# Will this change to a Trainium2 kernel pass its check?

The kernel runs 3 model parts in a row (tinyllama, hgrn, minicpm2) on the 8 cores of one Trainium2 chip. It is written with Tile and Bass and kept as a source tree under src/, which a build step joins into one file. The check builds it, runs it in the instruction-level simulator with the race detector on, and compares the outputs with a reference. The source before the change passes.

## The change

~~~diff
--- a/src/schedule.py
+++ b/src/schedule.py
@@ -92,10 +92,10 @@
     h_weights.bias(cx, h.p)
     m_weights.rotary(cx, m.p)
     run(ins[1])
+    run(ins[2])
     t.vectors.turn()
     h_weights.forget_bias(cx, h)
     m_weights.shape_rotary(cx, m.p)
-    run(ins[2])
     run(outs[0])
     h_gates.join_columns(cx, h)
     run(outs[1])
@@ -148,6 +148,8 @@
     run(keys)
     m_warm.warm_up(cx, m, 16)
     m_project.project(cx, m)
+    t_out.send_rows(cx, t, m.xall)
+    h_out.send_rows(cx, h, range(3))
     m_warm.warm_up(cx, m, 4)
     m_scores.scores(cx, m)
     m_warm.warm_up(cx, m, 10)
@@ -155,8 +157,6 @@
     m_warm.warm_up(cx, m, 16, "v3")
     m_output.output(cx, m)
     m_warm.warm_up(cx, m, 14, "v3")
-    t_out.send_rows(cx, t, m.mixall)
-    h_out.send_rows(cx, h, range(3))
 def decode_hidden(cx, h, m):
     m_ffn.ffn_in(cx, m)
     m_warm.warm_up(cx, m, 12, "wgu3")
--- a/src/states.py
+++ b/src/states.py
@@ -40,6 +40,6 @@
         *(gate(h.x1all, 0), h_wd),
         *(sent("x1_22"), k3, v3),
         *(sent("x3"), wo3, wgu3),
-        *(sent("mix3"), wd3),
+        *(sent("x13"), wd3),
     ]
 
~~~

## Review

The change moves run(ins[2]) before t.vectors.turn(), calls both send_rows earlier, that of t_out with m.xall instead of m.mixall, and gates wd3 on x13 instead of mix3. Which calls surround the moved lines in src/schedule.py from line 80 on?

~~~text
$ cat -n src/schedule.py | sed -n '81,160p'
81	    keep_warm(cx, 3, "wo")
82	    step(x1s[0], attends[2])
83	    keep_warm(cx, 3, "wo")
84	    run(x1s[0], attends[2], outputs[2])
85	    keep_warm(cx, 4, "w_gate")
86	    step(x1s[1])
87	    t_in.join_columns(cx, t)
88	    weave(ins[0], x1s[1], pause(5), x1s[2])
89	    step(ins[1])
90	    t_out.pad(cx, t)
91	    t.vectors.load(t.vectors.cleared)
92	    h_weights.bias(cx, h.p)
93	    m_weights.rotary(cx, m.p)
94	    run(ins[1])
95	    t.vectors.turn()
96	    h_weights.forget_bias(cx, h)
97	    m_weights.shape_rotary(cx, m.p)
98	    run(ins[2])
99	    run(outs[0])
100	    h_gates.join_columns(cx, h)
101	    run(outs[1])
102	    weave(outs[2], pause(1), t.ends[0])
103	    run(t.ends[1])
104	def keep_warm(cx, count, name="w_q"):
105	    w, here = cx.stream.get(name)
106	    warm(cx, count, w[:].rearrange("p k n -> p (k n)")[:, 0:512], here)
107	def recurrence(cx, t, h):
108	    three = range(3)
109	    h.glu_done, h.trail_free = t.glu_done, [t.down[2]]
110	    gates, h.x1s = ([f(cx, h, i) for i in three] for f in (h_gates.gates, h_output.finish))
111	    keep_warm(cx, 6, "yuf")
112	    step(gates[0])
113	    h_output.residual(cx, h, 0)
114	    h_output.residual(cx, h, 1)
115	    run(gates[0])
116	    h_output.send(cx, h, 0)
117	    step(t.ends[2])
118	    weave(gates[1], pause(5), t.ends[2])
119	    h.flow_free = t.y0[2]
120	    h_output.residual(cx, h, 2)
121	    h_output.send(cx, h, 1)
122	    keep_warm(cx, 6, "yuf")
123	    step(h.x1s[0])
124	    weave(gates[2], pause(1), h.x1s[0])
125	    h_output.send(cx, h, 2)
126	    keep_warm(cx, 6, "wo2")
127	def recurrence_feed_forward(cx, t, h):
128	    ins = [h_in.ffn_in(cx, h, i) for i in range(3)]
129	    out = lambda i, slot, *before: h_out.ffn_out(cx, h, i, slot, *cx.exchange.ends(*before))
130	    weave(ins[0], pause(1), h.x1s[1])
131	    step(h.x1s[2])
132	    weave(out(0, 0, "part"), h.x1s[2])
133	    run(ins[1])
134	    run(out(1, 1, "part"))
135	    run(ins[2])
136	    run(out(2, 0, "half0"))
137	    cx.stream.free("h_wd", cx.pe.now())
138	def decode_attention(cx, t, h, m):
139	    keys = m_cache.turn_keys(cx, m)
140	    for _ in range(5):
141	        step(keys)
142	    for i in (2, 0, 1):
143	        h_out.finish(cx, h, i)
144	    m.y1, m.early_free, m.hidden_free = h.y1[2], [h.x1[2]], cx.pe.now()
145	    m_entry.entry(cx, m)
146	    m_project.clear_queries(cx, m)
147	    m_ffn.shape_spread(cx, m)
148	    run(keys)
149	    m_warm.warm_up(cx, m, 16)
150	    m_project.project(cx, m)
151	    m_warm.warm_up(cx, m, 4)
152	    m_scores.scores(cx, m)
153	    m_warm.warm_up(cx, m, 10)
154	    m_values.values(cx, m)
155	    m_warm.warm_up(cx, m, 16, "v3")
156	    m_output.output(cx, m)
157	    m_warm.warm_up(cx, m, 14, "v3")
158	    t_out.send_rows(cx, t, m.mixall)
159	    h_out.send_rows(cx, h, range(3))
160	def decode_hidden(cx, h, m):
~~~

The change also replaces the mark mix3 by x13 in src/states.py. How does that file use these names?

~~~text
$ cat -n src/states.py | sed -n '1,60p'
1	from types import SimpleNamespace
2	from src.common.consts import Consts
3	from src.common.stream import Gate, Stream
4	from src.common.vectors import Vectors, own_rows
5	from src.hgrn import plan as h_plan, weights as h_weights
6	from src.minicpm2 import plan as m_plan, weights as m_weights
7	from src.tinyllama import output as t_output, plan as t_plan, weights as t_weights
8	def states(cx):
9	    t, h, m = SimpleNamespace(), SimpleNamespace(), SimpleNamespace()
10	    ti, hi, mi = cx.inputs("tinyllama"), cx.inputs("hgrn"), cx.inputs("minicpm2")
11	    cx.consts = Consts(cx)
12	    names, pieces = own_rows(h_weights.vectors(hi) + m_weights.vectors(mi))
13	    t.vectors = h.vectors = m.vectors = Vectors(cx, "late", names, pieces, cx.nc.gpsimd)
14	    t.own = Vectors(cx, "own_g", ["g", "g+"], t_weights.own_pieces(cx, ti), cx.nc.gpsimd, step=2, shuffle=t_output.own_order)
15	    t.gains = Vectors(cx, "gains", range(16), t_weights.gain_pieces(ti), cx.nc.scalar, step=16, area="parts", at=0)
16	    t.mixed, t.x1all, t.y0T, h.mixed, h.x1all, h.parts = {}, {}, {}, {}, {}, {}
17	    cx.stream = Stream(cx, order_of_loads(cx, t, h, ti, hi, mi))
18	    t.p = t_plan.plan(cx)
19	    h.p = h_plan.plan(cx, t.p)
20	    m.p = m_plan.plan(cx, h.p)
21	    for s, names in (
22	        (t, "x_read r hT projected turned v qkT p_read pT_read attended mixT x1 x1_turned hid parts down y0"),
23	        (h, "prepared s res clear x1 x1_turned hid y1"),
24	    ):
25	        for n in names.split():
26	            setattr(s, n, {})
27	    t.glu_done, t.next = None, h.p
28	    h.y0T, h.y0, h.trailed, h.done, h.gate_free = t.y0T, t.y0, [None, None], [None, None], [None, None]
29	    m.keys, h.rows, t.rows = {}, [], []
30	    return t, h, m
31	def order_of_loads(cx, t, h, ti, hi, mi):
32	    sent = lambda name: Gate(lambda: next(iter(cx.exchange.ends(name)), None))
33	    gate = lambda marks, i: Gate(lambda: marks.get(i))
34	    first, down = (lambda v: (v[:-3], v[-3:]))(t_weights.loads(cx, ti))
35	    yu_half, yuf, wo2, h_wgu, h_wd = h_weights.loads(hi)
36	    k3, wqkv3, v3, wo3, wgu3, wd3 = m_weights.loads(mi, lambda: t.x1.get(2))
37	    return [
38	        *first,
39	        *(gate(t.mixed, 2), yu_half, yuf, *down, wo2, h_wgu, wqkv3),
40	        *(gate(h.x1all, 0), h_wd),
41	        *(sent("x1_22"), k3, v3),
42	        *(sent("x3"), wo3, wgu3),
43	        *(sent("mix3"), wd3),
44	    ]
~~~

The diff names mixall, xall, the two send_rows functions and the marks mix3 and x13. Where in src/ do these names and the function turn stand?

~~~text
$ grep -rnE 'mixall|\bxall|send_rows|mix3|x13|def turn|turn\(' src
src/states.py:43:        *(sent("mix3"), wd3),
src/minicpm2/output.py:8:    x = p.mixall
src/minicpm2/output.py:10:    m = cx.pe.tick(chain(cx, bank.f[0:N, 0:OWN], [(x[:, k // GROUPS, N * (k % GROUPS) : N * (k % GROUPS) + N], w[:, k, :]) for k in range(8 * GROUPS)], {0: [*free, here, s.mixall]}))
src/minicpm2/output.py:18:    s.x1all = cx.exchange.gather("x13", p.xall[1][:], p.xm[1][:], end, stat)
src/minicpm2/values.py:11:    bank, m = turn(cx, blocks, new)
src/minicpm2/values.py:34:    s.mixall = cx.exchange.gather("mix3", p.mixall[:], p.mix[:].rearrange("p g i c -> p (g i c)"), end)
src/minicpm2/project.py:12:    x = p.xall[0]
src/minicpm2/project.py:13:    joined = join_halves(cx, x[:], N, N, s.xall)
src/minicpm2/project.py:14:    r = gathered_root(cx, p.cols[0:N, 0:3], x[:], 8, D, N, s.xall)
src/minicpm2/project.py:17:    m = cx.pe.tick(chain(cx, bank.f[0:N, 0:QKV], [(t, w[:, k, :]) for k, t in enumerate(operand(x))], {0: [*free, here, s.xall], 8: [joined]}))
src/minicpm2/project.py:23:    bank, m = turn(cx, [(lambda h, a=a: h[:, N * a : N * a + N], p.rot[:, a].rearrange("p c e -> p (c e)")) for a in range(GROUPS + 1)], end)
src/minicpm2/plan.py:10:    p.xall = [tile("entry", f"xall3_{i}", [128, 8, 50], at=800 * i) for i in range(2)]
src/minicpm2/plan.py:11:    p.mixall = tile("entry", "mixall3", [64, 8, ROWS], at=1600)
src/minicpm2/plan.py:19:    p.mix = tile("early", "mix3", [64, GROUPS, PAIRS, 2])
src/minicpm2/ffn.py:11:    x = p.xall[1]
src/minicpm2/ffn.py:30:    bank, m = turn(cx, blocks, end)
src/minicpm2/cache.py:6:def turn_keys(cx, s):
src/minicpm2/cache.py:11:        bank, m = turn(cx, blocks, here)
src/minicpm2/entry.py:24:    s.xall = cx.exchange.gather("x3", p.xall[0][:], p.xm[0][:], end, stat)
src/schedule.py:40:    t.gains.turn()
src/schedule.py:75:    t.own.turn()
src/schedule.py:95:    t.vectors.turn()
src/schedule.py:158:    t_out.send_rows(cx, t, m.mixall)
src/schedule.py:159:    h_out.send_rows(cx, h, range(3))
src/common/vectors.py:20:    def turn(self):
src/common/pipes.py:15:def blocks_in_turn(cx, blocks, tiles, cut, waits, then):
src/common/pipes.py:24:def turn(cx, blocks, *after):
src/common/pipes.py:33:def turn_out(cx, x, width, out, gains, *after):
src/common/pipes.py:36:    bank, mark = turn(cx, [(lambda h, b=b, w=w: h[0:w, n * b : n * b + n], x[:, 128 * b : 128 * b + w]) for b, w in enumerate(widths)], *after)
src/tinyllama/ffn_out.py:34:def send_rows(cx, s, *after):
src/tinyllama/project.py:29:    bank, m = turn(cx, [(lambda h, b=b: h[:, T * b : T * b + T], flat[:, 128 * b : 128 * b + 128]) for b in range(3)], end)
src/tinyllama/entry.py:11:        bank, m = turn(cx, [(lambda h, k=k: h[:, 128 * k : 128 * k + 128], x[:, k0 + k :: STEP]) for k in range(8)], here)
src/hgrn/ffn_out.py:16:def send_rows(cx, s, tiles, *after):
src/hgrn/gates.py:31:    for n, m in enumerate(blocks_in_turn(cx, blocks, operand(x), 8, waits, [joined])):
src/hgrn/ffn_in.py:21:    for n, m in enumerate(blocks_in_turn(cx, blocks, operand(x), 8, waits, [joined])):
~~~

The grep showed send_rows in tinyllama/ffn_out.py and hgrn/ffn_out.py, and the marks x13 and mix3 as names of gathers. What does the first send_rows read, wait for and send?

~~~text
$ cat -n src/tinyllama/ffn_out.py | sed -n '1,60p'
1	from src.common.norm import squares
2	from src.common.pipes import turn_out
3	from src.common.reduce import add_parts, groups_of, send_partial
4	from src.common.types import ALU, F32
5	from src.tinyllama.config import HALF, NEXT, NEXT_D, OWN, REST, T, WHOLE
6	def pad(cx, s):
7	    pool, wd2 = cx.nc.gpsimd, cx.stream.loads["wd2"].tile
8	    cx.hold_pool(*cx.progress(), *cx.stream.room("wd2"))
9	    for x in [wd2[HALF:128, 1, :]] + [h[HALF:128, T * WHOLE :] for h in s.p.hid]:
10	        s.padded = cx.pool.tick(pool.memset(x, 0.0))
11	def ffn_out(cx, s, i):
12	    p = s.p
13	    w = [cx.stream.get(f"wd{j}") for j in range(3)]
14	    hid = [p.hid[i][:, T * k : T * k + T] for k in range(WHOLE + 1)]
15	    rows = [w[k // 2][0][:, k % 2, :] for k in range(WHOLE + 1)]
16	    here = [s.padded, *(mark for _, mark in w)]
17	    slot = (2, 0, 1)[i]
18	    s.parts[i] = yield from send_partial(cx, f"part{i}", p.stage[slot], p.parts[i], groups_of(NEXT, REST), hid, rows, *here, s.hid[i], s.attended[2], *cx.exchange.ends("mix"))
19	    s.down[i] = cx.pe.now()
20	    if i == 2:
21	        for j in range(3):
22	            cx.stream.free(f"wd{j}", s.down[i])
23	def finish(cx, s, i):
24	    nc, p = cx.nc, s.p
25	    bank, m = add_parts(cx, p.parts[i], slice(0, T), s.parts[i])
26	    y = p.y0[i]
27	    cx.hold(nc.vector, m, s.x1[i])
28	    s.y0[i] = end = cx.dve.tick(nc.vector.tensor_tensor(y[:], bank.f[:, 0:256], p.x1[:, i, :], ALU.add))
29	    cx.arena.wide.give(bank, end)
30	    yield
31	    out = turn_out(cx, y, 256, p.y0m[i], s.vectors.col("h_g_a", 2), end, s.vectors.ready)
32	    stat = squares(cx, p.junk[:, 0:NEXT], y[:, 0:NEXT], p.y0m[i][:].bitcast(F32)[:, 128:129], end)
33	    s.y0T[i] = cx.exchange.gather(f"y0t{i}", s.next.y0T[i][:], p.y0m[i][:], out, stat)
34	def send_rows(cx, s, *after):
35	    for i, (y, every) in enumerate(zip(s.p.y0, s.p.mixed)):
36	        rows = every[:].rearrange("p c n -> p (c n)")
37	        for name, cols, own in (("rows", slice(0, NEXT_D), slice(0, NEXT)), ("rest", slice(NEXT_D, 8 * OWN), slice(NEXT, OWN))):
38	            part = rows[:, cols].rearrange("p (c n) -> p c n", c=8)
39	            s.rows.append(cx.exchange.gather(f"{name}{i}", part, y[:, own], s.y0[i], *after))
~~~

send_rows of hgrn was located at line 16 of its file. What does it read and wait for, and what does finish leave behind?

~~~text
$ cat -n src/hgrn/ffn_out.py | sed -n '1,60p'
1	from src.common.reduce import add_parts, groups_of, send_partial
2	from src.common.types import ALU
3	from src.hgrn.config import BLOCKS, OWN, T
4	def ffn_out(cx, s, i, slot, *free):
5	    p = s.p
6	    w, here = cx.stream.get("h_wd")
7	    hid = [p.hid[i][:, T * k : T * k + T] for k in range(BLOCKS)]
8	    early, late = s.hid[i]
9	    s.parts[i] = yield from send_partial(cx, f"half{i}", p.stage[slot], p.parts[i], groups_of(OWN), hid, [w[:, k, :] for k in range(BLOCKS)], here, early, *free, cut=2, then=[late])
10	def finish(cx, s, i):
11	    nc, p = cx.nc, s.p
12	    bank, m = add_parts(cx, p.parts[i], slice(0, T), s.parts[i])
13	    cx.hold(nc.vector, m, s.x1[i])
14	    s.y1[i] = cx.dve.tick(nc.vector.tensor_tensor(p.y1[i][:], bank.f[:, 0:OWN], p.x1[:, i, :], ALU.add))
15	    cx.arena.wide.give(bank, s.y1[i])
16	def send_rows(cx, s, tiles, *after):
17	    for i in tiles:
18	        s.rows.append(cx.exchange.gather(f"y1r{i}", s.p.parts[i][:], s.p.y1[i][:], s.y1[i], *after))
~~~

send_rows adds gathers on the exchange. Which semaphores and order does src/common/exchange.py use for gathers?

~~~text
$ cat -n src/common/exchange.py | sed -n '1,26p'
1	from src.common.order import Mark
2	from src.common.types import F32, I32
3	class Exchange:
4	    ARRIVALS = 16
5	    def __init__(self, cx):
6	        self.cx, self.sent = cx, []
7	    def gather(self, name, every, mine, *after):
8	        return self._send(name, every, mine, after, repeat="R p f -> S p R f")
9	    def scatter(self, name, every, mine, *after):
10	        return self._send(name, every, mine, after, rearrange="R p (S f) -> S p R f")
11	    def _send(self, name, every, mine, after, **pattern):
12	        cx, pool = self.cx, self.cx.nc.gpsimd
13	        arrived, done = (cx.tc.alloc_semaphore(f"{name}_{end}") for end in ("in", "out"))
14	        cx.hold(pool, *after)
15	        pool.remote_dma_broadcast_einops(every.bitcast(I32), mine.bitcast(I32), remote_sem=arrived, local_sem=done, **pattern)
16	        end = Mark(done, pool.remote_dma_broadcast_local_sem_inc)
17	        self.sent.append((name, end))
18	        return Mark(arrived, self.ARRIVALS)
19	    def open(self):
20	        cx, t = self.cx, self.cx.consts.minus_half
21	        every = cx.arena.tile("const", "hello", [128, 8, 1], F32)
22	        self.opened = self.gather("hello", every[:], t[:], cx.consts.half_ready)
23	    def ends(self, *kinds):
24	        return [end for name, end in self.sent if name.startswith(kinds)]
25	    def finish(self):
26	        self.cx.hold(self.cx.nc.gpsimd, self.opened, *self.ends(""))
~~~

The rows and rest gathers write s.p.mixed of tinyllama. Where does src/tinyllama/plan.py place mixed and y0?

~~~text
$ cat -n src/tinyllama/plan.py | sed -n '1,36p'
1	from types import SimpleNamespace
2	from src.common.types import F32
3	def plan(cx):
4	    tile, three = cx.arena.tile, range(3)
5	    p = SimpleNamespace()
6	    p.cs, p.cs_in, p.ready = tile("const", "cs", [128, 3, 2, 32]), {}, {}
7	    p.cos, p.sin = tile("const", "cosf", [128, 3, 64], F32), tile("const", "sinf", [128, 3, 64], F32)
8	    p.cols = tile("const", "cols", [128, 16], F32)
9	    p.soft_cols = tile("const", "soft_cols", [128, 36], F32)
10	    p.junk = tile("early", "junk", [128, 256], F32)
11	    p.hT = [tile("early", f"hT{i}", [128, 16, 128]) for i in three]
12	    p.qkT = tile("early", "qkT", [128, 3, 384])
13	    p.v = tile("early", "v", [128, 3, 64])
14	    p.first, p.second = (tile("early", n, [128, 5, 64], F32) for n in ("first", "second"))
15	    p.rot = [tile("early", f"rot{i}", [128, 6, 64]) for i in range(2)]
16	    cx.arena.reuse("early", 1024)
17	    p.glu = [tile("early", f"glu{i}", [128, 512], F32) for i in three]
18	    p.row = [tile("early", f"row{i}", [128, 128], F32) for i in three]
19	    cx.arena.reuse("early", 13312)
20	    p.hid = [tile("early", f"hid{i}", [128, 768]) for i in three]
21	    p.y0m = [tile("early", f"y0m{i}", [128, 258]) for i in three]
22	    p.mixT = [tile("flow", f"mixT{i}", [128, 256]) for i in three]
23	    p.x1 = tile("flow", "x1", [128, 3, 256], F32)
24	    p.x1m = [tile("flow", f"x1m{i}", [128, 258]) for i in three]
25	    p.y0 = [tile("flow", f"y0_{i}", [128, 256]) for i in three]
26	    p.xb = [tile("flow", f"xb{i}", [128, 256]) for i in range(2)]
27	    p.xown = tile("flow", "xown", [128, 3, 256])
28	    p.mixed = [tile("mix", f"mixed{i}", [128, 8, 256]) for i in three]
29	    p.x1all = [tile("entry", f"x1all{i}", [128, 8, 258]) for i in three]
30	    p.parts = [tile("parts", f"parts{i}", [128, 8, 256]) for i in three]
31	    p.wide_junk = tile("entry", "wide_junk", [128, 2048], at=2 * 4128)
32	    p.stage = [tile("work", f"stage{i}", [128, 8, 256]) for i in range(2)]
33	    p.stage.append(tile("work", "stage2", [128, 8, 256], at=8192))
34	    p.p = tile("work", "p", [128, 4, 384])
35	    p.pT = tile("work", "pT", [128, 4, 384])
36	    return p
~~~

The plan shows mixed of tinyllama in area mix. Where does src/minicpm2/weights.py place the load wqkv3?

~~~text
$ cat -n src/minicpm2/weights.py | sed -n '1,34p'
1	from src.common.order import Mark
2	from src.common.rows import cut, paired, plain
3	from src.common.stream import Load
4	from src.common.types import ALU
5	from src.minicpm2.config import BLOCKS, E, FF, FF_ROWS, GROUPS, N, OWN, QKV
6	def loads(ins, until):
7	    cache = lambda n: [(lambda t: t[:], ins[n].rearrange("b o (p j) e -> p (b o) (j e)", j=BLOCKS))]
8	    qkv = []
9	    for n, lo, w in (("w_q", 0, OWN), ("w_k", OWN, E), ("w_v", OWN + E, E)):
10	        qkv += paired(ins[n], lo, w, OWN)
11	    small = lambda name, shape, pieces, step: Load(name, shape, cut(pieces, step))
12	    down = [(lambda t: t[:].rearrange("p (c j) n -> p c (j n)", j=2), ins["w_down"].rearrange("(c p j) n -> p c (j n)", p=FF_ROWS, j=2))]
13	    return [
14	        Load("k3", [128, N, BLOCKS * E], cache("k_past")),
15	        Load("wqkv3", [128, 12, QKV], qkv, place=("mix", 0), until=until),
16	        Load("v3", [128, N, BLOCKS * E], cache("v_past")),
17	        small("wo3", [64, 8 * GROUPS, OWN], plain(ins["w_o"], p=64), 12),
18	        small("wgu3", [128, 12, 2 * FF], paired(ins["w_gate"], 0, FF, OWN) + paired(ins["w_up"], FF, FF, OWN), 2),
19	        small("wd3", [FF_ROWS, 32, OWN], down, 4),
20	    ]
21	def vectors(ins):
22	    return [("m_" + n, ins[n]) for n in ("g_a", "g_m")]
23	def rotary(cx, p):
24	    nc, ins = cx.nc, cx.inputs("minicpm2")
25	    sem = cx.tc.alloc_semaphore("minicpm2_rotary")
26	    for j, n in enumerate(("cos", "sin")):
27	        nc.gpsimd.dma_start(out=p.cs[:, j, :], in_=ins[n].rearrange("o e -> (o e)").partition_broadcast(N)).then_inc(sem, 16)
28	    p.cs_in = Mark(sem, 32)
29	def shape_rotary(cx, p):
30	    dve = cx.nc.vector
31	    cx.hold(dve, p.cs_in)
32	    for h in range(2):
33	        cx.dve.tick(dve.tensor_copy(p.cos[:, 32 * h : 32 * h + 32], p.cs[:, 0, :]))
34	        p.ready = cx.dve.tick(dve.tensor_scalar(p.sin[:, 32 * h : 32 * h + 32], p.cs[:, 1, :], (-1.0, 1.0)[h], None, ALU.mult))
~~~

The y1r gathers overwrite the tiles that add_parts reads. What does src/common/reduce.py read, on which engine, and what marks its end?

~~~text
$ cat -n src/common/reduce.py | sed -n '1,45p'
1	from src.common.types import ACT
2	def groups_of(own, rest=0):
3	    out = [(slice(2 * own * j, 2 * own * (j + 1)), lambda t, j=j: t[:, 2 * j : 2 * j + 2, 0:own], own) for j in range(4)]
4	    if rest:
5	        out.append((slice(8 * own, 8 * (own + rest)), lambda t: t[:, :, own : own + rest], rest))
6	    return out
7	def send_partial(cx, name, stage, every, groups, lhs, weights, *after, cut=0, then=()):
8	    nc, pe, ends = cx.nc, cx.nc.tensor, []
9	    banks = {}
10	    def add(j, ks):
11	        cols = groups[j][0]
12	        for k in ks:
13	            inst = pe.matmul(banks[j].f[:, 0 : cols.stop - cols.start], lhs[k], weights[k][:, cols], start=k == 0, stop=k == len(lhs) - 1)
14	        return inst
15	    def take(j):
16	        banks[j], free = cx.arena.wide.take()
17	        cx.hold(pe, *free, *after)
18	    for j in range(len(groups) if cut else 0):
19	        take(j)
20	        add(j, range(cut))
21	        yield
22	    for j, (cols, part, shape) in enumerate(groups):
23	        if not cut:
24	            take(j)
25	        cx.hold(pe, *then)
26	        width, bank = cols.stop - cols.start, banks[j]
27	        m = cx.pe.tick(add(j, range(cut, len(lhs))))
28	        src = bank.f[:, 0:width].rearrange("p (c n) -> p c n", n=shape)
29	        if j % 2:
30	            cx.hold(nc.vector, m, *after)
31	            end = cx.dve.tick(nc.vector.tensor_copy(part(stage), src))
32	        else:
33	            cx.hold(nc.scalar, m, *after)
34	            end = cx.act.tick(nc.scalar.activation(part(stage), src, ACT.Copy))
35	        cx.arena.wide.give(bank, end)
36	        ends.append(end)
37	        yield
38	    return cx.exchange.scatter(name, every[:], stage[:].rearrange("p c n -> p (c n)"), *ends)
39	def add_parts(cx, every, rows, arrived):
40	    pe, n = cx.nc.tensor, every.shape[2]
41	    bank, free = cx.arena.wide.take()
42	    cx.hold(pe, *free, arrived, cx.consts.ready)
43	    for c in range(8):
44	        inst = pe.matmul(bank.f[0 : rows.stop - rows.start, 0:n], cx.consts.eye[:, rows], every[:, c, :], start=c == 0, stop=c == 7)
45	    return bank, cx.pe.tick(inst)
~~~

m.xall is the arrival of the x3 gather at entry line 24. What must each core have finished before it sends x3?

~~~text
$ cat -n src/minicpm2/entry.py | sed -n '1,24p'
1	from src.common.norm import squares
2	from src.common.types import ACT, F32
3	from src.minicpm2.config import FIRST, HALF, N, OWN
4	def entry(cx, s):
5	    nc, p = cx.nc, s.p
6	    gains = s.vectors.col("m_g_a", 2)
7	    y, pick = p.y1[2], cx.consts.eye[:, FIRST : FIRST + N]
8	    (rows, free_rows), (cols, free_cols) = cx.arena.wide.take(), cx.arena.small.take()
9	    cx.hold(nc.tensor, s.y1, *free_rows, *free_cols)
10	    nc.tensor.matmul(cols.f[:, 0:N], y[:, 0:128], pick, start=True, stop=True)
11	    m = cx.pe.tick(nc.tensor.matmul(cols.f[0:HALF, N : 2 * N], y[:, 128:OWN], pick, start=True, stop=True))
12	    r = cx.pe.tick(nc.tensor.matmul(rows.f[0:N, 0:OWN], pick, y[:], start=True, stop=True))
13	    for x in p.xm:
14	        cx.hold_pool(*s.early_free)
15	        clear = cx.pool.tick(nc.gpsimd.memset(x[:], 0.0))
16	    cx.hold(nc.scalar, m, clear)
17	    cx.act.tick(nc.scalar.activation(p.xm[0][:, 0:N], cols.f[:, 0:N], ACT.Copy, scale=gains[:, 0:1]))
18	    end = cx.act.tick(nc.scalar.activation(p.xm[0][0:HALF, N : 2 * N], cols.f[0:HALF, N : 2 * N], ACT.Copy, scale=gains[0:HALF, 1:2]))
19	    cx.arena.small.give(cols, end)
20	    cx.hold(nc.vector, r, *s.early_free)
21	    s.res = cx.dve.tick(nc.vector.tensor_copy(p.res[:], rows.f[0:N, 0:OWN]))
22	    cx.arena.wide.give(rows, s.res)
23	    stat = squares(cx, p.junk[0:N, 0:OWN], p.res[:], p.xm[0][0:N].bitcast(F32)[:, N : N + 1], s.res)
24	    s.xall = cx.exchange.gather("x3", p.xall[0][:], p.xm[0][:], end, stat)
~~~

The x3 send follows the y1 picks, the clearing of xm, the copies into xm[0] and the squares of its core, and weights line 15 places wqkv3 at offset 0 of area mix, where the rows gathers land. Which engines read wqkv3 in project?

~~~text
$ cat -n src/minicpm2/project.py | sed -n '1,34p'
1	from src.common.norm import gathered_root
2	from src.common.pipes import chain, turn
3	from src.common.rope import rotate
4	from src.common.rows import join_halves
5	from src.common.types import ACT, ALU
6	from src.minicpm2.config import D, E, GROUPS, N, QKV, SCORE_SCALE
7	def operand(every):
8	    return [every[:, k, 0:N] for k in range(8)] + [every[:, 2 * k, N : 2 * N] for k in range(4)]
9	def project(cx, s):
10	    nc, p = cx.nc, s.p
11	    w, here = cx.stream.get("wqkv3")
12	    x = p.xall[0]
13	    joined = join_halves(cx, x[:], N, N, s.xall)
14	    r = gathered_root(cx, p.cols[0:N, 0:3], x[:], 8, D, N, s.xall)
15	    scale = p.cols[0:N, 2:3]
16	    bank, free = cx.arena.wide.take()
17	    m = cx.pe.tick(chain(cx, bank.f[0:N, 0:QKV], [(t, w[:, k, :]) for k, t in enumerate(operand(x))], {0: [*free, here, s.xall], 8: [joined]}))
18	    heads = bank.f[0:N, 0 : (GROUPS + 1) * E].rearrange("p (h e) -> p h e", e=E)
19	    read, end = rotate(cx, [p.rot[:, :, c, :] for c in range(2)], heads, p.cos[:], p.sin[:], scale, p.first[:], p.second[:], m, r, p.ready, s.hidden_free)
20	    cx.hold(nc.scalar, read)
21	    s.v = cx.act.tick(nc.scalar.activation(p.v[:], bank.f[0:N, (GROUPS + 1) * E : QKV], ACT.Copy, scale=scale))
22	    cx.arena.wide.give(bank, s.v)
23	    bank, m = turn(cx, [(lambda h, a=a: h[:, N * a : N * a + N], p.rot[:, a].rearrange("p c e -> p (c e)")) for a in range(GROUPS + 1)], end)
24	    cx.hold(nc.vector, m, s.q_clear)
25	    for c in range(2):
26	        half = slice(64 * c, 64 * c + 64)
27	        src = bank.h[half, 0 : (GROUPS + 1) * N].rearrange("p (a i c) -> p i a c", a=GROUPS + 1, c=2)[:, :, :, c]
28	        dst = p.q[half].rearrange("p (i s) -> p i s", s=78)[:, :, GROUPS * c : GROUPS * c + GROUPS]
29	        cx.dve.tick(nc.vector.tensor_scalar(dst, src[:, :, 0:GROUPS], SCORE_SCALE, None, ALU.mult))
30	        s.operands = cx.dve.tick(nc.vector.tensor_copy(p.k[half], src[:, :, GROUPS]))
31	    cx.arena.small.give(bank, s.operands)
32	def clear_queries(cx, s):
33	    cx.hold_pool(s.hidden_free)
34	    s.q_clear = cx.pool.tick(cx.nc.gpsimd.memset(s.p.q[:], 0.0))
~~~

The mark m.mixall comes from the gather at values line 34, which used to stand ahead of the rows. What does values wait for?

~~~text
$ cat -n src/minicpm2/values.py | sed -n '1,34p'
1	from src.common.pipes import turn
2	from src.common.types import ALU
3	from src.minicpm2.config import BLOCKS, E, GROUPS, N, PAST, ROWS
4	def values(cx, s):
5	    nc, p = cx.nc, s.p
6	    v, here = cx.stream.get("v3")
7	    cx.hold(nc.vector, s.weights, cx.consts.own_in)
8	    new = cx.dve.tick(nc.vector.tensor_scalar(p.new[:], cx.consts.own[:], p.p[:, PAST : PAST + 1], None, ALU.mult))
9	    blocks = [(lambda h, j=j: h[:, ROWS * j : ROWS * j + ROWS], p.p[:, 128 * j : 128 * j + 128]) for j in range(BLOCKS)]
10	    blocks.append((lambda h: h[0:N, ROWS * BLOCKS : ROWS * BLOCKS + ROWS], p.new[:]))
11	    bank, m = turn(cx, blocks, new)
12	    cx.hold(nc.vector, m)
13	    flat = p.pT[:].rearrange("p j r -> p (j r)")
14	    cut = BLOCKS * ROWS
15	    cx.dve.tick(nc.vector.tensor_copy(flat[:, 0:cut], bank.h[:, 0:cut]))
16	    end = cx.dve.tick(nc.vector.tensor_copy(flat[0:N, cut:], bank.h[0:N, cut : cut + ROWS]))
17	    cx.arena.small.give(bank, end)
18	    out, free = cx.arena.wide.take()
19	    cx.hold(nc.tensor, *free, end, here, s.v)
20	    for c in range(2):
21	        own = p.pT[0:N, BLOCKS].rearrange("p (i c g) -> p i c g", c=2, g=GROUPS)[:, :, c, :]
22	        nc.tensor.matmul(out.f[64 * c : 64 * c + 64, 0 : ROWS // 2], p.v[:], own, start=True, stop=True)
23	    for b in range(N):
24	        half, cols = out.f[64 * (b % 2) : 64 * (b % 2) + 64, :], slice(GROUPS * (b // 2), GROUPS * (b // 2) + GROUPS)
25	        for j in range(BLOCKS):
26	            inst = nc.tensor.matmul(half[:, cols], v[:, b, E * j : E * j + E], p.pT[:, j, GROUPS * b : GROUPS * b + GROUPS], start=False, stop=j == BLOCKS - 1, skip_group_check=True)
27	    m = cx.pe.tick(inst)
28	    cx.stream.free("v3", m)
29	    cx.hold(nc.vector, m)
30	    for c in range(2):
31	        half = out.f[64 * c : 64 * c + 64, 0 : ROWS // 2].rearrange("p (i g) -> p g i", g=GROUPS)
32	        end = cx.dve.tick(nc.vector.tensor_copy(p.mix[:, :, :, c], half))
33	    cx.arena.wide.give(out, end)
34	    s.mixall = cx.exchange.gather("mix3", p.mixall[:], p.mix[:].rearrange("p g i c -> p (g i c)"), end)
~~~

Project line 17 reads wqkv3 on the tensor engine after x3 has arrived, and values lines 27 to 34 tie the mix3 send to later tensor work. Does the check report the unordered remote write over wqkv3?

## Verdict

1. The change issues the rows, rest and y1r gathers after project, the rows and rest held by m.xall instead of m.mixall and the y1r issued behind them on gpsimd, moves wd3's gate to x13, and runs ins[2] before vectors.turn.
2. weights.py line 15 places wqkv3 at offset 0 of area mix. tinyllama plan line 28 places mixed0 there, 8 * 256 * 2 = 4096 bytes. The rows gathers write this tile on every core.
3. Before, m.mixall meant that each core had sent mix3. values lines 19 to 34 put that after s.v and the tensor work behind project line 17, so wqkv3 had been read on every core.
4. Now m.xall shows only that each core sent x3 (entry line 24), before its project. The same arrival starts the matmuls of project line 17. A core can write mixed0 while another core, or itself, still reads wqkv3. The other mark passed to exchange line 14 for them, s.y0[i], does not cover these reads. This should fire.
5. y1r over parts: the x3 send follows vector work at entry lines 20 and 21, through the squares of line 23, behind the holds of each finish on add_parts, so these reads are over.

Forecast: data race.

## The check

~~~text
tile_stack_tinyllama_hgrn_minicpm2.py: 46 modules, 1692 lines
E   concourse.bass_interp.WorkerRaceCondition: Worker process crashed during simulation: 1 (exit code 1), 4 (exit code 1), 5 (exit code 1), 6 (exit code 1), 7 (exit code 1)
E   Worker 1 raised bass_rust.RaceCondition: Multi-core race on timed_kernel/mixed0_173: prior op issued by core 0, current op issued by core 0 (detected on core 0)
E   WRITE(timed_kernel/mixed0_173) without proper synchronization with prior op READ(timed_kernel/wqkv3_126) which is core 0 PE instruction #1831, but this WRITE is only synchronized with core 0 PE instructions through #1815.
E   Prior Instruction I-3323 :  PE Matmult out=[dt.float32@bank5_set:[[512, 128], [1, 320]]] in=[dt.bfloat16@timed_kernel/wqkv3_126_set:[[3840, 128], [1, 320]], dt.bfloat16@timed_kernel/eye_95_set:[[128, 128], [1, 128]]] start_tensor_calc=True stop_tensor_calc=True tile_size=(128, 128) tile_position=(0, 0)  update:S[pe]++1 layer=timed_kernel
E   Current Instruction I-3369 :  PL RemoteDMABroadcastHostgenTriggerAnt wait:S[x3_in]>=16 out=[dt.int32@timed_kernel/mixed0_173_set:[[1024, 128], [1, 768]]] in=[dt.int32@timed_kernel/y0_0_167_set:[[128, 128], [1, 96]]] contiguous_bytes=384 remote_sem=178 remote_sem_name=rows0_in local_sem_update=SyncUpdate(sync_type='semaphore', id=179, ant_name='rows0_out', update_mode='sem-add-imm', update_value=16, update_reg=None) src_stride_d=0 src_stride_i=262144 src_stride_j=0 dst_stride_s=384 dst_stride_i=262144 dst_stride_j=0 dim_i=128 dim_j=1 dst_shared=False cce=0 cce_dtype=0 replica_group_size=8 port_peer_only=False  layer=timed_kernel
E   Prior READ AP: PhysicalAccessPattern(ap=[[3840, 128], [1, 320]], offset=0, dtype=dt.bfloat16, dynamic_ap_info=None, memref='timed_kernel/wqkv3_126', memsetref='timed_kernel/wqkv3_126_set', shape_register=None, bass_ap=None)
E   Current WRITE AP: PhysicalAccessPattern(ap=[[1024, 128], [1, 96]], offset=0, dtype=dt.int32, dynamic_ap_info=None, memref='timed_kernel/mixed0_173', memsetref='timed_kernel/mixed0_173_set', shape_register=None, bass_ap=None)
E   Shadow view of prior READ:1781
E   Shadow view of current WRITE:1820
E   Prior Instruction Traceback:
E     File "test_sim_stack_tinyllama_hgrn_minicpm2.py", line 1161, in test_tile_stack_tinyllama_hgrn_minicpm2
E       _rtest()
E     File "test_sim_stack_tinyllama_hgrn_minicpm2.py", line 867, in test_tile_stack_tinyllama_hgrn_minicpm2
E       _ret = tile_stack_tinyllama_hgrn_minicpm2_kernel(tc, ins, outs)
E     File "src/main.py:6, in tile_stack_tinyllama_hgrn_minicpm2_kernel
E       schedule__build(tc, ins, outs)
E     File "src/schedule.py:20, in schedule__build
E       schedule__decode_attention(cx, t, h, m)
E     File "src/schedule.py:149, in schedule__decode_attention
E       minicpm2_warm__warm_up(cx, m, 16)
E     File "src/minicpm2/warm.py:5, in minicpm2_warm__warm_up
E       common_pipes__warm(cx, count, w[:, 0, 0:minicpm2_config__QKV], here)
E     File "src/common/pipes.py:6, in common_pipes__warm
E       inst = cx.nc.tensor.matmul(bank.f[:, 0 : rhs.shape[-1]], cx.consts.eye[:], rhs, start=True, stop=True)
E   Current Instruction Traceback:
E     File "test_sim_stack_tinyllama_hgrn_minicpm2.py", line 1161, in test_tile_stack_tinyllama_hgrn_minicpm2
E       _rtest()
E     File "test_sim_stack_tinyllama_hgrn_minicpm2.py", line 867, in test_tile_stack_tinyllama_hgrn_minicpm2
E       _ret = tile_stack_tinyllama_hgrn_minicpm2_kernel(tc, ins, outs)
E     File "src/main.py:6, in tile_stack_tinyllama_hgrn_minicpm2_kernel
E       schedule__build(tc, ins, outs)
E     File "src/schedule.py:20, in schedule__build
E       schedule__decode_attention(cx, t, h, m)
E     File "src/schedule.py:151, in schedule__decode_attention
E       tinyllama_ffn_out__send_rows(cx, t, m.xall)
E     File "src/tinyllama/ffn_out.py:39, in tinyllama_ffn_out__send_rows
E       s.rows.append(cx.exchange.gather(f"{name}{i}", part, y[:, own], s.y0[i], *after))
E     File "src/common/exchange.py:8, in gather
E       return self._send(name, every, mine, after, repeat="R p f -> S p R f")
E     File "src/common/exchange.py:15, in _send
...
E     File "concourse/bass.py", line 830, in remote_dma_broadcast_einops
E   caused by RuntimeError: in instruction I-3369: OpDebugInfo(OpDebugInfoData { op_name: None, tensorizer_id: None, filename: Some("tile_stack_tinyllama_hgrn_minicpm2.py"), lineno: Some(126), bass_funcname: Some("common_exchange__Exchange._send"), kernel_name: Some("test_tile_stack_tinyllama_hgrn_minicpm2:timed_kernel"), 
E   (The other workers' errors are in this exception's `raised`, and on stderr.)
1 failed
~~~

## Finding the cause

The detector confirms the race: the remote write of mixed0 held by x3_in against a tensor read of wqkv3 from the warm_up at schedule line 149. Which tile does warm_up read by default, at src/minicpm2/warm.py?

~~~text
$ cat -n src/minicpm2/warm.py | sed -n '1,5p'
1	from src.common.pipes import warm
2	from src.minicpm2.config import QKV
3	def warm_up(cx, s, count, name="wqkv3"):
4	    w, here = cx.stream.get(name)
5	    warm(cx, count, w[:, 0, 0:QKV], here)
~~~

The output quotes one worker's error. Which pair of tiles do the errors in check.log name?

~~~text
$ grep -rnE 'WRITE\(|READ\(|Current Instruction I-|Prior Instruction I-' check.log
371:E   WRITE(timed_kernel/mixed0_173) without proper synchronization with prior op READ(timed_kernel/wqkv3_126) which is core 0 PE instruction #1831, but this WRITE is only synchronized with core 0 PE instructions through #1815.
373:E   Prior Instruction I-3323 :  PE Matmult out=[dt.float32@bank5_set:[[512, 128], [1, 320]]] in=[dt.bfloat16@timed_kernel/wqkv3_126_set:[[3840, 128], [1, 320]], dt.bfloat16@timed_kernel/eye_95_set:[[128, 128], [1, 128]]] start_tensor_calc=True stop_tensor_calc=True tile_size=(128, 128) tile_position=(0, 0)  update:
374:E   Current Instruction I-3369 :  PL RemoteDMABroadcastHostgenTriggerAnt wait:S[x3_in]>=16 out=[dt.int32@timed_kernel/mixed0_173_set:[[1024, 128], [1, 768]]] in=[dt.int32@timed_kernel/y0_0_167_set:[[128, 128], [1, 96]]] contiguous_bytes=384 remote_sem=178 remote_sem_name=rows0_in local_sem_update=SyncUpdate(sync_ty
~~~

Do row and gathered_root take small banks, and do they give them back, at src/common/norm.py?

~~~text
$ cat -n src/common/norm.py | sed -n '1,27p'
1	from src.common.types import ACT, ALU, AX, EPS, F32
2	def squares(cx, junk, x, out, *after):
3	    cx.hold(cx.nc.scalar, cx.squared, *after)
4	    cx.squared = cx.act.tick(cx.nc.scalar.activation(junk, x, ACT.Square, accum_out=out))
5	    return cx.squared
6	def inverse_root(cx, out, mean, ss, width, *after):
7	    nc, n = cx.nc, out.shape[0]
8	    cx.hold(nc.vector, *after)
9	    m = cx.dve.tick(nc.vector.tensor_scalar(mean, ss, 1.0 / width, EPS, ALU.mult, ALU.add))
10	    cx.hold_pool(m, cx.consts.ready)
11	    return cx.pool.tick(nc.gpsimd.tensor_tensor(out, mean, cx.consts.minus_half[0:n], ALU.pow))
12	def gathered_root(cx, cols, every, slots, width, n, *after):
13	    nc = cx.nc
14	    pitch = every.shape[2] // 2
15	    parts = every[0:n].rearrange("p c f -> p (c f)").bitcast(F32).rearrange("p (c f) -> p f c", f=pitch)[:, pitch - 1, 0:slots]
16	    cx.hold(nc.vector, *after)
17	    m = cx.dve.tick(nc.vector.tensor_reduce(cols[:, 0:1], parts, AX.X, ALU.add))
18	    return inverse_root(cx, cols[:, 2:3], cols[:, 1:2], cols[:, 0:1], width, m)
19	def row(cx, out, scale, *after):
20	    nc = cx.nc
21	    bank, free = cx.arena.small.take()
22	    cx.hold(nc.tensor, *free, cx.consts.ready, *after)
23	    m = cx.pe.tick(nc.tensor.matmul(bank.f[:, 0:128], scale.to_broadcast([128, 128]), cx.consts.eye32[:], start=True, stop=True))
24	    cx.hold(nc.scalar, m)
25	    end = cx.act.tick(nc.scalar.activation(out, bank.f[:, 0:128], ACT.Copy))
26	    cx.arena.small.give(bank, end)
27	    return end
~~~

The send of x13 stands on output line 18. Which engines does turn_out in src/common/pipes.py put to work, and does gpsimd stand among them?

~~~text
$ cat -n src/common/pipes.py | sed -n '1,42p'
1	from src.common.types import ACT
2	def warm(cx, count, rhs, *after):
3	    bank, free = cx.arena.wide.take()
4	    cx.hold(cx.nc.tensor, *free, *after)
5	    for _ in range(count):
6	        inst = cx.nc.tensor.matmul(bank.f[:, 0 : rhs.shape[-1]], cx.consts.eye[:], rhs, start=True, stop=True)
7	    cx.arena.wide.give(bank, cx.pe.tick(inst))
8	def chain(cx, out, pairs, waits=None):
9	    pe, last = cx.nc.tensor, len(pairs) - 1
10	    for k, (lhsT, rhs) in enumerate(pairs):
11	        if waits and k in waits:
12	            cx.hold(pe, *waits[k])
13	        inst = pe.matmul(out, lhsT, rhs, start=k == 0, stop=k == last)
14	    return inst
15	def blocks_in_turn(cx, blocks, tiles, cut, waits, then):
16	    pe = cx.nc.tensor
17	    for last, ks in ((False, range(cut)), (True, range(cut, len(tiles)))):
18	        cx.hold(pe, *(then if last else ()))
19	        for (out, first, w), hold in zip(blocks, waits):
20	            cx.hold(pe, *(() if last else hold))
21	            for k in ks:
22	                inst = pe.matmul(out, w(k), tiles[k], start=first and k == 0, stop=k == len(tiles) - 1, skip_group_check=True)
23	            yield cx.pe.tick(inst) if last else None
24	def turn(cx, blocks, *after):
25	    pe, bank = cx.nc.tensor, cx.arena.small.take()
26	    bank, free = bank
27	    cx.hold(pe, *free, cx.consts.ready, *after)
28	    for out, in_ in blocks:
29	        k = in_.shape[0]
30	        lo = in_.base_partition()
31	        inst = pe.transpose(out(bank.h), in_, cx.consts.eye[lo : lo + k, lo : lo + k])
32	    return bank, cx.pe.tick(inst)
33	def turn_out(cx, x, width, out, gains, *after):
34	    nc, n = cx.nc, x.shape[0]
35	    widths = [min(128, width - 128 * b) for b in range(-(-width // 128))]
36	    bank, mark = turn(cx, [(lambda h, b=b, w=w: h[0:w, n * b : n * b + n], x[:, 128 * b : 128 * b + w]) for b, w in enumerate(widths)], *after)
37	    cx.hold(nc.scalar, mark)
38	    for b, w in enumerate(widths):
39	        inst = nc.scalar.activation(out[0:w, n * b : n * b + n], bank.h[0:w, n * b : n * b + n], ACT.Copy, scale=gains[0:w, b : b + 1])
40	        end = cx.act.tick(inst)
41	    cx.arena.small.give(bank, end)
42	    return end
~~~

The log names the single pair mixed0 and wqkv3 in each error it quotes; row, warm and turn_out give their banks back, turn hands its bank to its caller, and gpsimd is not in turn_out or squares. The cure restores the mixall mark directly after values. Does the check then pass?

The race detector names the rows0 write to mixed0, held by x3_in >= 16, against a tensor matmul on wqkv3 in the warm-up of schedule line 149. The cause is the change at schedule line 151, which waits on m.xall. The x3 send of a core (entry line 24) precedes its project, and weights line 15 puts wqkv3 at offset 0 of area mix, under mixed0 and mixed1. The mix3 arrival is the mark that covers each core's tensor work up to values line 27, and so the warm_up of schedule line 155 in the changed file's numbering. The send can stay ahead of output, directly after values, once that mark exists.

~~~diff
--- a/src/schedule.py
+++ b/src/schedule.py
@@ -148,12 +148,12 @@
     run(keys)
     m_warm.warm_up(cx, m, 16)
     m_project.project(cx, m)
-    t_out.send_rows(cx, t, m.xall)
-    h_out.send_rows(cx, h, range(3))
     m_warm.warm_up(cx, m, 4)
     m_scores.scores(cx, m)
     m_warm.warm_up(cx, m, 10)
     m_values.values(cx, m)
+    t_out.send_rows(cx, t, m.mixall)
+    h_out.send_rows(cx, h, range(3))
     m_warm.warm_up(cx, m, 16, "v3")
     m_output.output(cx, m)
     m_warm.warm_up(cx, m, 14, "v3")
~~~

The check likely passes: each rows write waits for mix3 from all cores, which follows their last read of wqkv3. The rows then leave before output instead of after it, and the x13 gate of wd3 and the moved turn stay as changed.

~~~text
tile_stack_tinyllama_hgrn_minicpm2.py: 46 modules, 1692 lines
Relative error of output 0 in the simulator: 4.345e-03
Relative error of output 1 in the simulator: 6.004e-03
Relative error of output 2 in the simulator: 5.919e-03
1 passed
~~~

The fix was run again with one part left out at a time (lines of the changed kernel):
- src/schedule.py:151: needed; without it: E   AssertionError: semaphore name "rows0_in" already allocated
- src/schedule.py:157: needed; without it: E   concourse.bass_interp.WorkerFailure: Worker process crashed during simulation: 1 (exit code 1), 2 (exit code 1), 3 (exit code 1), 4 (exit code 1), 5 (exit code 1), 6 (exit code 1), 7 (exit code 1)

## Why

In src/schedule.py the change sent the rows gathers right after project, held by m.xall, the arrival of x3. They write mixed0 to mixed2 in area mix, where src/minicpm2/weights.py places wqkv3 at offset 0. The x3 send does not wait for the warm-up of line 149 or for project, which read wqkv3. The RaceCondition names the rows0 write to mixed0, waiting on x3_in, against a matmul of that warm-up on wqkv3, both on core 0. The version that passed sends the rows after values, held by m.mixall; mark and place changed together, so the runs do not isolate either.

Held by x3, whose send does not follow the later reads of wqkv3, the rows raced; held by mix3, sent after those reads, they passed, both after output and directly after values.

Read before the verdict: src/schedule.py:81-160, src/states.py:1-60, src/tinyllama/ffn_out.py:1-60, src/hgrn/ffn_out.py:1-60, src/common/exchange.py:1-26, src/tinyllama/plan.py:1-36, src/minicpm2/weights.py:1-34, src/common/reduce.py:1-45, src/minicpm2/entry.py:1-24, src/minicpm2/project.py:1-34, src/minicpm2/values.py:1-34.
